# Will this change to a Trainium2 kernel pass its check?

The kernel runs 3 model parts in a row (internlm, longf, tinymoe) on the 8 cores of one Trainium2 chip. It is written with Tile and Bass and kept as a source tree under src/, which a build step joins into one file. The check builds it, runs it in the instruction-level simulator with the race detector on, and compares the outputs with a reference. The source before the change passes.

## The change

~~~diff
--- a/src/common/consts.py
+++ b/src/common/consts.py
@@ -1,8 +1,5 @@
 from src.common.types import ALU, BF16, CORES, F32, FREE, P
 MASKED = -(2.0**100)
-ROWS = P // CORES
-TILES = 4
-PAD = (TILES - 1) * ROWS
 def keep(nc, tile, columns, compare, base, step, fill):
     nc.gpsimd.affine_select(
         out=tile, in_=tile, pattern=[[columns, tile.shape[-1]]], compare_op=compare, fill=fill, base=base, channel_multiplier=step
@@ -16,11 +13,8 @@
         self.since = area.take("since", [P, P], BF16, "load-out")
         self.half = area.take("half", [P, 1], F32, "load-out")
         self.eighth = area.take("eighth", [P, P], BF16, "load-out")
-        self.owned = area.take("owned", [P, PAD + ROWS + PAD], BF16, "load-out")
         nc.gpsimd.memset(self.ident[:], 1.0)
         keep(nc, self.ident[:], -1, ALU.is_equal, 0, 1, 0.0)
-        nc.gpsimd.memset(self.owned[:], 0.0)
-        self.spread_owners(self.owned[:, PAD : PAD + ROWS])
         nc.gpsimd.memset(self.upto[:], 0.0)
         keep(nc, self.upto[:], -1, ALU.is_ge, 0, 1, MASKED)
         nc.gpsimd.memset(self.half[:], -0.5)
@@ -34,9 +28,6 @@
         rows = out.shape[-1]
         blocks = self.ident[: CORES * rows, : CORES * rows].rearrange("p (r t) -> p t r", t=rows)
         self.nc.vector.reduce_max(out, blocks, axis=FREE)
-    def owners(self, tile):
-        first = PAD - ROWS * tile
-        return self.owned[:, first : first + ROWS * TILES]
     def row(self, which, rows, width, matrix=None):
         return (matrix or self.ident)[0:rows, which : which + 1].to_broadcast([rows, width])
 
--- a/src/common/memory.py
+++ b/src/common/memory.py
@@ -3,9 +3,7 @@
 WEIGHTS2 = CONSTANTS_END
 X_OWN = WEIGHTS2 + 23_040
 Y_ALL = X_OWN + 2560
-PARTS = Y_ALL + 8192
-OWN_ROWS = PARTS + 6144
-BIASES = OWN_ROWS + 4096
+BIASES = Y_ALL + 5 * 4096
 WORK = BIASES + 1792
 WORK_END = END
 EARLY = C
--- a/src/common/program.py
+++ b/src/common/program.py
@@ -2,7 +2,7 @@
 from src.common.consts import Consts
 from src.common.order import Marks
 from src.common.stream import Stream
-CONSTANTS_END = SMALL + 1312
+CONSTANTS_END = SMALL + 1088
 class Program:
     def __init__(self, tc, ins, outs, stack):
         self.tc, self.nc, self.ins, self.outs = tc, tc.nc, ins, outs
--- a/src/common/stream.py
+++ b/src/common/stream.py
@@ -8,7 +8,7 @@
     src: Any
     queue: str = "sync"
 class Stream:
-    def __init__(self, tc, marks, ring=12, soft=5):
+    def __init__(self, tc, marks, ring=12, soft=3):
         self.tc, self.nc, self.marks, self.count = tc, tc.nc, marks, 0
         self.hard = cycle([tc.alloc_semaphore(f"stream_{n}") for n in range(ring)])
         self.soft = cycle([tc.alloc_semaphore(f"soft_{n}") for n in range(soft)])
--- a/src/longf/attention.py
+++ b/src/longf/attention.py
@@ -2,7 +2,7 @@
 from src.common.evac import copy
 from src.common.pe import chain, flip
 from src.common.softmax import softmax
-from src.common.types import BF16, CORES, F32, P
+from src.common.types import BF16, F32, P
 from src.longf.config import HEAD, HEADS, NEAR, NEAR_TILES, SCALE, TILES
 @dataclass(frozen=True)
 class Group:
@@ -54,9 +54,7 @@
         turned = plan.weighted[group][h]
         pairs = [(plan.qkv[:, key, at : at + HEAD], turned[:, n, : group.count]) for n, key in enumerate(group.keys)]
         chain(k.nc, sums[h * HEAD : (h + 1) * HEAD, :], pairs)
-    copy(k.nc, "act", out, sums[:] if group.count == NEAR else sums[:].rearrange("e (s t) -> e s t", s=CORES))
-def owned(plan, j):
-    return plan.mix[:].rearrange("e (s j t) -> e s j t", s=CORES, j=TILES)[:, :, j, :]
+    copy(k.nc, "act", out, sums[:])
 def gather_near(link, plan):
     link.gather(plan.near_mix_all[:], plan.near_mix[:], "R e t -> S e R t")
 def scatter_own(link, plan):
--- a/src/longf/config.py
+++ b/src/longf/config.py
@@ -9,7 +9,6 @@
 HIDDEN = 3072
 HIDDEN_STEPS = HIDDEN // 8 // 128
 OWN = TOKENS // 8
-ROWS_A_TILE = OWN // TILES
 HALF = WIDTH // 2
 SCALE = 0.125
 EPS = 1e-5
--- a/src/longf/loads.py
+++ b/src/longf/loads.py
@@ -2,7 +2,7 @@
 from src.common.first import arms
 from src.common.stream import Load
 from src.common.types import ENGINE, P
-from src.longf.config import HALF, HEAD, HEADS, NORMS, OWN, ROW_DOWN, ROW_NORMS, ROW_O, ROW_QKV, ROWS_A_TILE, TILES, WORKERS
+from src.longf.config import HALF, HEAD, HEADS, NORMS, OWN, ROW_DOWN, ROW_NORMS, ROW_O, ROW_QKV, WORKERS
 from src.longf.tokens import rows_of
 HEAD_COLUMNS = HEADS * HEAD
 def by_step(src):
@@ -27,9 +27,8 @@
         yield Load(tile, tile[:], by_step(k.ins[f"longf_{name}"][:, :]))
 def load_own_rows(k, plan, before):
     for rank, _ in arms(k.tc, ENGINE.SP):
-        for j in range(TILES):
-            rows = rows_of(before, j)[rank * ROWS_A_TILE : (rank + 1) * ROWS_A_TILE, :]
-            for h in range(2):
-                at = h * OWN + j * ROWS_A_TILE
-                k.nc.sync.dma_start(out=plan.x_own[at : at + ROWS_A_TILE, :], in_=rows[:, h * HALF : (h + 1) * HALF])
+        tile, first = divmod(rank * OWN, P)
+        rows = rows_of(before, tile)[first : first + OWN, :]
+        for h in range(2):
+            k.nc.sync.dma_start(out=plan.x_own[h * OWN : (h + 1) * OWN, :], in_=rows[:, h * HALF : (h + 1) * HALF])
 
--- a/src/longf/near.py
+++ b/src/longf/near.py
@@ -4,7 +4,7 @@
 from src.common.norms import row_stats, scale_and_shift, standardize
 from src.common.pe import chain, cut, flip
 from src.common.types import ALU, BF16, F32, FN, P
-from src.longf.config import EPS, HALF, HIDDEN_STEPS, NEAR, NEAR_OWN, NORMS, ROW_DOWN, ROW_NORMS, ROW_O, ROWS, STEPS, WIDTH, WINDOW, WORKERS
+from src.longf.config import EPS, HALF, HIDDEN_STEPS, NEAR, NEAR_OWN, ROW_DOWN, ROW_O, ROWS, STEPS, WIDTH, WINDOW, WORKERS
 from src.longf.params import norm_of
 from src.longf.tokens import rows_of
 HALVES = (slice(0, HALF), slice(HALF, WIDTH))
@@ -71,10 +71,4 @@
 def norm_sums(k, link, plan):
     norm_rows(k, plan, plan.near_rows[:], plan.near_sums)
     rows.gather(link, plan.near_out_rows[:], plan.near_rows[:])
-def keep_rows(k, plan, which):
-    source, op, name = ((plan.near_rows, ALU.mult, "g_m"), (plan.own_out, ALU.add, "b_m"))[which]
-    spread = [k.sums.take("spread", [NEAR_OWN, HALF], F32) for _ in range(2)]
-    wide_chain(k, spread, [(k.consts.row(ROW_NORMS + NORMS.index(name), ROWS, NEAR_OWN), plan.rows[:])], True, True)
-    for half, bank in zip(HALVES, spread):
-        k.nc.vector.tensor_tensor(plan.own_out[:, half], source[:, half], bank[:], op)
 
--- a/src/longf/own.py
+++ b/src/longf/own.py
@@ -1,23 +1,8 @@
 from src.common.evac import copy
-from src.common.norms import scale_and_shift, standardize_pairs
+from src.common.norms import add_parts, scale_and_shift, standardize_pairs
 from src.common.pe import chain, cut, flip
 from src.common.types import ALU, BF16, CORES, F32, FN, P
-from src.longf.config import (
-    EPS,
-    HALF,
-    HIDDEN_STEPS,
-    NORMS,
-    OWN,
-    ROW_DOWN,
-    ROW_NORMS,
-    ROW_O,
-    ROWS,
-    ROWS_A_TILE,
-    STEPS,
-    TILES,
-    TOKENS,
-    WORKERS,
-)
+from src.longf.config import EPS, HALF, HIDDEN_STEPS, NORMS, OWN, ROW_DOWN, ROW_NORMS, ROW_O, ROWS, STEPS, TOKENS, WORKERS
 from src.longf.params import norm_of, up_bias
 BLOCKS = HALF // P
 LAST = ("g_m", "b_m")
@@ -38,6 +23,7 @@
         gain, bias = norm_of(plan, "a", s)
         scale_and_shift(k.nc, ("dve", "act")[h], plan.midT[:, s, :], bank[:, b, h * OWN : (h + 1) * OWN], gain, bias)
     link.gather(plan.midT_all[:], plan.midT[:], "R p s t -> S p R s t")
+    k.nc.vector.tensor_single_scalar(plan.eighth[:], plan.params[:, 0:STEPS, ROW_DOWN], 1.0 / CORES, ALU.mult)
 def spread_norm(k, plan, n):
     out = k.sums.take("spread", [P, HALF], F32)
     for h in range(2):
@@ -47,40 +33,38 @@
 def lift(k, plan, f):
     bank = k.own.take("hidden2", [P, TOKENS], F32)
     chain(k.nc, bank[:], [(plan.w_up[:, s, f * P : (f + 1) * P], plan.midT_all[:, :, s, :]) for s in range(STEPS)])
-    out = plan.hidden[:, f, :].rearrange("p (j r t) -> p r j t", j=TILES, r=CORES)
-    tokens = bank[:].rearrange("p (r j t) -> p r j t", j=TILES, r=CORES)
-    k.nc.scalar.activation(out, tokens, FN.Gelu_apprx_tanh, bias=up_bias(plan, f))
-def lower(k, plan, j, h):
-    bank = k.own.take("down2", [P, HALF], F32)
-    tokens, columns = slice(j * P, (j + 1) * P), slice(h * HALF, (h + 1) * HALF)
-    chain(k.nc, bank[:], [(plan.hidden[:, f, tokens], plan.w_down[:, f, columns]) for f in range(HIDDEN_STEPS)])
-    copy(k.nc, ("act", "dve")[h], plan.part[:, j, columns], bank[:])
-def scatter_parts(link, plan, n):
-    tiles = slice(2 * n, 2 * n + 2)
-    link.scatter(plan.parts[n][:], plan.part[:, tiles, :], "R (S t) j c -> S (R t) j c", t=ROWS_A_TILE)
-def rows_of(plan, rank):
-    return plan.midT_all[:, rank].rearrange("p s t -> p (s t)")
+    k.nc.scalar.activation(plan.hidden[:, f, :], bank[:], FN.Gelu_apprx_tanh, bias=up_bias(plan, f))
+def lower(k, plan, s):
+    bank = k.own.take("down2", [P, TOKENS], F32)
+    chain(k.nc, bank[:], [(plan.w_down[:, f, s * P : (s + 1) * P], plan.hidden[:, f, :]) for f in range(HIDDEN_STEPS)])
+    sums, bias = bank[:].rearrange("p (r t) -> p r t", t=OWN), plan.eighth[:, s : s + 1]
+    part = plan.part[s // BLOCKS][:, :, s % BLOCKS, :]
+    if s % 2:
+        k.nc.scalar.activation(part, sums, FN.Identity, bias=bias)
+    else:
+        k.nc.vector.tensor_scalar_add(part, sums, bias)
+def scatter_parts(link, plan, h):
+    link.scatter(plan.parts[h][:], plan.part[h][:].rearrange("p r s t -> p r (s t)"), "R p S c -> S p R c")
+def add(k, plan):
+    for h in range(2):
+        out = plan.total[:, h * BLOCKS : (h + 1) * BLOCKS, :].rearrange("p s t -> p (s t)")
+        add_parts(k.nc, out, plan.parts[h][:])
 def finish(k, plan):
-    bank = k.lone.take("rows", [P, HALF], F32)
-    for h in range(2):
-        rows, columns = bank[h * OWN : (h + 1) * OWN, :], slice(h * HALF, (h + 1) * HALF)
-        for b in range(BLOCKS):
-            pair = (plan.midT[:, h * BLOCKS + b, :], k.consts.ident[:])
-            k.nc.tensor.matmul(rows[:, b * P : (b + 1) * P], lhsT=pair[0], rhs=pair[1], start=b == 0, stop=False, skip_group_check=True)
-        parts = [(k.consts.owners(j), plan.parts[j // 2][:, j % 2, columns]) for j in range(TILES)]
-        pairs = [(k.consts.row(ROW_DOWN, ROWS, OWN), plan.rows[:, columns]), *parts]
-        for n, (lhsT, rhs) in enumerate(pairs):
-            k.nc.tensor.matmul(rows, lhsT=lhsT, rhs=rhs, start=False, stop=n == len(pairs) - 1, skip_group_check=True)
-    standardize_pairs(k.nc, plan.wide[:], bank[:], EPS, plan.scratch.take(), k.consts.half[:])
-    for out, op, n in ((plan.wide[:], ALU.mult, 0), (rows_of(plan, 0), ALU.add, 1)):
-        k.nc.vector.tensor_tensor(out, plan.wide[:], plan.norms[:, n, :], op)
+    bank = k.lone.take("rows", [P, BLOCKS, P], F32)
+    for s in range(STEPS):
+        h, b = divmod(s, BLOCKS)
+        pairs = [(t[:, s, :], k.consts.ident[:]) for t in (plan.midT, plan.total)]
+        chain(k.nc, bank[h * OWN : (h + 1) * OWN, b, :], pairs)
+    standardize_pairs(k.nc, plan.wide[:], bank[:].rearrange("p b c -> p (b c)"), EPS, plan.scratch.take(), k.consts.half[:])
+    for out, op, n in ((plan.wide, ALU.mult, 0), (plan.y, ALU.add, 1)):
+        k.nc.vector.tensor_tensor(out[:], plan.wide[:], plan.norms[:, n, :], op)
 def send(link, plan):
-    plan.landed = link.to_first([plan.midT_all[:]], [(lambda rank: plan.midT_all[:, rank], plan.midT_all[:, 0])])
+    y = plan.y[:].rearrange("p (s t) -> p s t", s=STEPS)
+    plan.landed = link.to_first([plan.midT_all[:]], [(lambda rank: plan.midT_all[:, rank], y)])
 def store_output(k, plan):
-    tiles = k.outs[1][:, :].rearrange("(j r t) (h c) -> h j t r c", j=TILES, t=ROWS_A_TILE, h=2)
+    rows = k.outs[1][:, :].rearrange("(r t) (h c) -> h t r c", t=OWN, h=2)
     for h, queue in enumerate((k.nc.scalar, k.nc.sync)):
-        for j in range(TILES):
-            at = h * OWN + j * ROWS_A_TILE
-            mine = slice(at, at + ROWS_A_TILE)
-            queue.dma_start(out=tiles[h, j], in_=plan.midT_all[mine].rearrange("p r s t -> p r (s t)"))
+        half = slice(h * OWN, (h + 1) * OWN)
+        queue.dma_start(out=rows[h][:, 0, :], in_=plan.y[half, :])
+        queue.dma_start(out=rows[h][:, 1:, :], in_=plan.midT_all[half, 1:].rearrange("p r s t -> p r (s t)"))
 
--- a/src/longf/plan.py
+++ b/src/longf/plan.py
@@ -1,5 +1,5 @@
 from src.common.arena import D
-from src.common.memory import BIASES, EARLY, GATHERED, LATE, OWN_ROWS, PARTS, WEIGHTS2, WORK, WORK_END, X_OWN
+from src.common.memory import BIASES, EARLY, GATHERED, LATE, WEIGHTS2, WORK, WORK_END, X_OWN, Y_ALL
 from src.common.types import BF16, CORES, F32, P
 from src.longf.config import HALF, HEADS, HIDDEN_STEPS, NEAR, NEAR_OWN, NEAR_TILES, OWN, QKV, ROWS, STEPS, TILES, TOKENS, WIDTH
 class Plan:
@@ -26,11 +26,11 @@
         s = k.area(WORK, WORK_END - 1760)
         self.mix = s.take("mix2", [P, TOKENS], BF16, "attn2-ffn2")
         self.mix_all = s.take("mix2_all", [P, CORES, OWN], BF16, "attn2-ffn2")
+        self.near_wide = s.ring("near_wide", [NEAR, WIDTH], BF16, 1, "crit2")
         self.scored, self.weighted, self.flipped = {}, {}, {}
     def _near(self, k):
         s = k.area(LATE, LATE + 24_576)
         self.xT = s.ring("x2T", [P, STEPS, P], BF16, 2, "attn2-crit2")
-        self.near_wide = s.ring("near_wide", [NEAR, WIDTH], BF16, 1, "crit2")
         self.near_mix = s.take("near_mix", [P, NEAR], BF16, "attn2-crit2")
         self.near_mix_all = s.take("near_mix_all", [P, CORES, NEAR], BF16, "attn2-crit2")
         self.near_mask = s.take("near_mask", [NEAR, NEAR_TILES * P], BF16, "attn2-crit2")
@@ -38,26 +38,28 @@
         self.near_hidden = s.take("near_hidden", [P, HIDDEN_STEPS, NEAR], BF16, "crit2")
         self.near_midT = s.take("near_midT", [P, STEPS, NEAR], BF16, "crit2")
         self.near_parts = s.take("near_parts", [NEAR, WIDTH], BF16, "attn2-crit2")
+        self.near_rows = s.take("near_rows", [NEAR_OWN, WIDTH], BF16, "crit2")
         self.near_out_rows = s.take("near_out_rows", [NEAR, WIDTH], BF16, "attn2-crit2")
+        self.near_owners = s.take("near_owners", [NEAR, NEAR_OWN], BF16, "attn2-crit2")
         s = k.area(D + 1536, D + 3520)
-        self.near_owners = s.take("near_owners", [NEAR, NEAR_OWN], BF16, "attn2-out")
         self.norms = s.take("norms", [P, 2, HALF], BF16, "attn2-ffn2")
         self.params = s.take("params", [P, 2 * STEPS + 1, 8], F32, "attn2-ffn2")
-        s = k.area(WORK_END - 1760, WORK_END - 160)
+        s = k.area(WORK_END - 1760, WORK_END)
         self.scratch = s.ring("scratch2", [P, 24], F32, 2, "crit2-ffn2")
     def _own(self, k):
-        s = k.area(OWN_ROWS, BIASES)
-        self.near_rows = s.take("near_rows", [NEAR_OWN, WIDTH], BF16, "crit2-out")
-        self.own_out = s.take("own_out", [NEAR_OWN, WIDTH], BF16, "crit2-out")
+        s = k.area(X_OWN, Y_ALL)
+        self.total = s.take("total2", [P, STEPS, OWN], BF16, "ffn2")
         self.midT = s.take("mid2T", [P, STEPS, OWN], BF16, "ffn2")
         s = k.area(WEIGHTS2, WEIGHTS2 + 4608)
         self.hidden = s.take("hidden2", [P, HIDDEN_STEPS, TOKENS], BF16, "ffn2-out")
         self.wide = s.take("wide2", [P, HALF], BF16, "ffn2-out")
+        self.y = s.take("y2", [P, HALF], BF16, "ffn2-out")
         s = k.area(WEIGHTS2 + 4608, WEIGHTS2 + 13_824)
-        self.part = s.take("part2", [P, TILES, WIDTH], BF16, "moe")
+        self.part = [s.take("part2", [P, CORES, STEPS // 2, OWN], BF16, "moe") for _ in range(2)]
         s = k.area(GATHERED + 12_288, GATHERED + 20_480)
         self.midT_all = s.take("mid2T_all", [P, CORES, STEPS, OWN], BF16, "attn2-ffn2")
         self.x_own = s.take("x2_own", [P, HALF], BF16, "attn2-ffn2")
-        s = k.area(PARTS, OWN_ROWS)
-        self.parts = [s.take("parts2", [P, TILES // 2, WIDTH], BF16, "ffn2") for _ in range(TILES // 2)]
+        self.eighth = s.take("b_down_eighth", [P, STEPS], F32, "attn2-ffn2")
+        s = k.area(D + 28_672, D + 36_864)
+        self.parts = [s.take("parts2", [P, CORES, STEPS // 2 * OWN], BF16, "attn2-ffn2") for _ in range(2)]
 
--- a/src/schedule.py
+++ b/src/schedule.py
@@ -89,8 +89,6 @@
             lambda: near.lower(k, self.link, p),
             lambda: near.sum_parts(k, p),
             lambda: near.norm_sums(k, self.link, p),
-            lambda: near.keep_rows(k, p, 0),
-            lambda: near.keep_rows(k, p, 1),
         )
         near_attention = (
             lambda: attention2.score_heads(k, p, group),
@@ -104,6 +102,7 @@
             lambda: own.gather_mid(k, self.link, p),
             lambda: own.scatter_parts(self.link, p, 0),
             lambda: own.scatter_parts(self.link, p, 1),
+            lambda: own.add(k, p),
             lambda: own.finish(k, p),
             lambda: own.send(self.link, p),
         )
@@ -127,12 +126,12 @@
             "load_own": lambda: loads2.load_own_rows(k, p, self.one),
             "weigh2": lambda j: attention2.weigh(k, p, tile(j)),
             "flip_weights2": lambda j: attention2.flip_weights(k, p, tile(j)),
-            "mix2": lambda j: attention2.mix_values(k, p, tile(j), attention2.owned(p, j)),
+            "mix2": lambda j: attention2.mix_values(k, p, tile(j), p.mix[:, j * 128 : (j + 1) * 128]),
             "near_attend": lambda n: near_attention[n](),
             "near": lambda n: near_steps[n](),
             "own": lambda n: own_steps[n](),
             "own_lift": lambda f: own.lift(k, p, f),
-            "own_lower": lambda j: [own.lower(k, p, j, h) for h in range(2)],
+            "own_lower": lambda s: own.lower(k, p, s),
         }
     def tinymoe(self):
         k, p = self.k, self.three
@@ -150,8 +149,8 @@
                 self.sums = experts3.output_banks(k)
             experts3.lower(k, p, x, hidden[x], self.sums)
         last_steps = (
-            lambda: (output3.partial(k, p, self.sums), output3.scatter(self.link, p), output3.residual(k, p, self.two.own_out)),
-            lambda: output3.finish(k, self.link, p, self.two.near_owners[:]),
+            lambda: (output3.partial(k, p, self.sums), output3.scatter(self.link, p)),
+            lambda: output3.finish(k, self.link, p),
             lambda: self.link.collect(
                 [self.two.landed, p.landed],
                 lambda: (own.store_output(k, self.two), output3.store(k, p)),
--- a/src/score.py
+++ b/src/score.py
@@ -62,7 +62,7 @@
 load_lift = step("load_lift")
 load_lower = step("load_lower")
 INTERNLM = (
-    spread_gain(), wake(20), scale(0), flip(0), stats(0), load_biases(), load_rows(), load_lift(1, 0),
+    spread_gain(), wake(20), scale(0), flip(0), stats(0), load_biases(), load_rows(),
     project(0, 0), project(0, 1), scale(1), flip(1), stats(1), scale(2), project(0, 2), project(0, 3), turn(0), load_w_o(), stats(2),
     load_heads(), project(1, 0), project(1, 1), flip(2), project(1, 2), scale(3), flip_heads(0), weigh(0), project(1, 3),
     turn(1), stats(3),
@@ -78,18 +78,19 @@
 )
 LONGF = (
     near_attend(0), mix(4), near_attend(1), near(0), warm(2), near_attend(2), near_attend(3),
-    flip_rows(), weigh2(0), mark(2), load_small(), load_lift(0, 1, after=2), load_lift(1, 1), load_lower(0), near_out(4),
+    flip_rows(), weigh2(0), mark(2), load_small(), load_lift(0, 1, after=2), load_lift(1, after=2), near_out(4),
     near(1), far_out(3), near(2), far_out(2), near(3), near(4), near(5), near(6),
-    weigh2(1), far_out(4), merge_gains(), far_out(0),
-    near(7), near_out(0), near(8), mark_sent(3), flip2(3), project2(3), load_lift(2, after=3), flip_heads2(3), load_own(),
+    weigh2(1), merge_gains(), far_out(4),
+    near(7), far_out(0), near(8), mark_sent(3), flip2(3), project2(3), load_lower(0, after=3), load_lift(2), flip_heads2(3), near_out(0),
+    load_own(),
 )
 TINYMOE = (
     flip3(), keep3(), far_out(1), links(1), weigh2(2), lift(0, 0), flip_weights2(0), lift(0, 1), mix2(0), flip_weights2(1), weigh2(3),
     lift(0, 2), mix2(1), flip_weights2(2), lift(0, 3), mix2(2), flip_weights2(3), lift(1, 0), mix2(3), own(0), load_lower(1), load_lift(3),
-    load_lower(2), scales(), send_far(), near(9), lift(1, 1), lift(1, 2), near(10), factors(), gate(0), lift(1, 3), gate(1),
+    load_lower(2), scales(), send_far(), lift(1, 1), lift(1, 2), factors(), gate(0), lift(1, 3), gate(1),
     spread_norm(0), spread_norm(1), lower(0), lift(2, 0), lift(2, 1), own(1), lift(2, 2), lift(2, 3), own(2), mark_sent(6),
-    load_lift(4, after=6), load_lower(3), load_lower(4), gate(2), lower(1), expert(3), own_lift(0), own_lift(1), own_lift(2),
-    own_lower(0), own_lower(1), own(3), own_lower(2), own_lower(3), own(4),
-    store_near(1, 2, 3, 4), store_far(), expert(4), own(5), lower(4), finish(0), own(6), finish(1), finish(2),
+    load_lower(3, after=6), load_lift(4), load_lower(4), gate(2), lower(1), expert(3), lower(3), own_lift(0), own_lift(1), own_lift(2),
+    own_lower(0), own_lower(1), own_lower(2), own(3), own_lower(3), own_lower(4), own_lower(5), own(4),
+    store_near(1, 2, 3, 4), store_far(), lift(4), gate(4), own(5), lower(4), finish(0), own(6), own(7), finish(1), finish(2),
 )
 
--- a/src/tinymoe/config.py
+++ b/src/tinymoe/config.py
@@ -5,7 +5,7 @@
 HIDDEN = 512
 STEPS = WIDTH // 128
 HIDDEN_STEPS = HIDDEN // 128
-OWN = TOKENS // 8
+COLUMNS = WIDTH // 8
 BANK_COLUMNS = 512
 EPS = 1e-6
 
--- a/src/tinymoe/experts.py
+++ b/src/tinymoe/experts.py
@@ -1,6 +1,6 @@
 from src.common.pe import chain
 from src.common.types import ALU, F32, FN, P
-from src.tinymoe.config import BANK_COLUMNS, EXPERTS, HIDDEN_STEPS, STEPS, TOKENS, WIDTH
+from src.tinymoe.config import BANK_COLUMNS, EXPERTS, HIDDEN_STEPS, SOURCE_WIDTH, TOKENS, WIDTH
 from src.tinymoe.tokens import ORDER
 def lift_banks(k, count=2):
     return [k.lifts.take("lift", [P, HIDDEN_STEPS, TOKENS], F32) for _ in range(count)]
@@ -23,12 +23,21 @@
     nc.vector.tensor_tensor(hidden[:], gated[:], lifted[:], ALU.mult)
     return hidden
 def lower(k, plan, x, hidden, sums):
+    if x == EXPERTS - 1:
+        for c, bank in enumerate(sums):
+            residual(k, plan, c, bank)
     for c, bank in enumerate(sums):
         for f in range(HIDDEN_STEPS):
             columns = plan.down[x][:, f, c * BANK_COLUMNS : (c + 1) * BANK_COLUMNS]
             first, last = (x, f) == (0, 0), (x, f) == (EXPERTS - 1, HIDDEN_STEPS - 1)
             end = k.nc.tensor.matmul(bank[:], lhsT=hidden[:, f, :], rhs=columns, start=first, stop=last, skip_group_check=True)
     return end
+def residual(k, plan, c, bank):
+    for at in range(0, BANK_COLUMNS, 2 * P):
+        s = (c * BANK_COLUMNS + at) // (2 * P) % (SOURCE_WIDTH // (2 * P))
+        for b in range(2):
+            out = bank[:, at + b : at + 2 * P : 2]
+            k.nc.tensor.matmul(out, lhsT=plan.yT[:, 2 * s + b, :], rhs=k.consts.eighth[:], start=False, stop=False, skip_group_check=True)
 def output_banks(k):
     return [k.arena.psum("down3", [TOKENS, BANK_COLUMNS], F32, bank) for bank in (1, 6, 7)][: WIDTH // BANK_COLUMNS]
 
--- a/src/tinymoe/output.py
+++ b/src/tinymoe/output.py
@@ -1,32 +1,17 @@
-from src.common import rows
 from src.common.evac import copy
-from src.common.types import F32
-from src.tinymoe.config import BANK_COLUMNS, OWN, SOURCE_WIDTH, WIDTH
+from src.common.norms import add_parts
+from src.common.types import CORES
+from src.tinymoe.config import BANK_COLUMNS
 def partial(k, plan, sums):
     for c, bank in enumerate(sums):
         copy(k.nc, "act", plan.part[:, c * BANK_COLUMNS : (c + 1) * BANK_COLUMNS], bank[:])
 def scatter(link, plan):
-    rows.scatter(link, plan.parts[:], plan.part[:])
-def residual(k, plan, rows):
-    plan.totals = [k.arena.psum("total3", [OWN, BANK_COLUMNS], F32, bank) for bank in (1, 6, 7)]
-    for at in range(0, WIDTH, BANK_COLUMNS // 2):
-        c, n = divmod(at, BANK_COLUMNS)
-        source = rows[:, at % SOURCE_WIDTH : at % SOURCE_WIDTH + BANK_COLUMNS // 2]
-        out = plan.totals[c][:, n : n + BANK_COLUMNS // 2]
-        k.nc.tensor.matmul(out, lhsT=k.consts.ident[0:OWN, 0:OWN], rhs=source, start=n == 0, stop=False, skip_group_check=True)
-def finish(k, link, plan, owners):
-    mine = plan.y_all[0:OWN, :]
-    for c, total in enumerate(plan.totals):
-        columns = slice(c * BANK_COLUMNS, (c + 1) * BANK_COLUMNS)
-        k.nc.tensor.matmul(total[:], lhsT=owners, rhs=plan.parts[:, columns], start=False, stop=True, skip_group_check=True)
-        if c < len(plan.totals) - 1:
-            copy(k.nc, ("act", "dve")[c], mine[:, columns], total[:])
-            continue
-        half = BANK_COLUMNS // 2
-        for n, engine in enumerate(("act", "dve")):
-            some = slice(n * half, (n + 1) * half)
-            copy(k.nc, engine, mine[:, columns][:, some], total[:, some])
-    plan.landed = link.to_first([plan.y_all[:]], [(lambda rank: plan.y_all[rank * OWN : (rank + 1) * OWN, :], mine)])
+    link.scatter(plan.parts[:], plan.part[:], "R t (S c) -> S t R c")
+def finish(k, link, plan):
+    add_parts(k.nc, plan.total[:], plan.parts[:])
+    plan.landed = link.to_first([plan.y_all[:]], [(lambda rank: plan.y_all[:, rank, :], plan.total[:])])
 def store(k, plan):
-    k.nc.sync.dma_start(out=k.outs[2][:, :], in_=plan.y_all[:])
+    columns = k.outs[2][:, :].rearrange("t (r c) -> t r c", r=CORES)
+    k.nc.sync.dma_start(out=columns[:, 0, :], in_=plan.total[:])
+    k.nc.sync.dma_start(out=columns[:, 1:, :], in_=plan.y_all[:, 1:, :])
 
--- a/src/tinymoe/plan.py
+++ b/src/tinymoe/plan.py
@@ -1,7 +1,7 @@
 from src.common.arena import A, B, C, D
 from src.common.memory import GATHERED, WORK, WORK_END
-from src.common.types import BF16, F32, P
-from src.tinymoe.config import EXPERTS, HIDDEN, HIDDEN_STEPS, SOURCE_WIDTH, STEPS, TOKENS, WIDTH
+from src.common.types import BF16, CORES, F32, P
+from src.tinymoe.config import COLUMNS, EXPERTS, HIDDEN, HIDDEN_STEPS, SOURCE_WIDTH, STEPS, TOKENS, WIDTH
 MATRIX = 12_288
 PLACES = (
     (A, "attn1-moe", A + 2 * MATRIX, "attn2-moe"),
@@ -19,9 +19,9 @@
             self.up.append(a.sbuf("up", [P, STEPS, HIDDEN], BF16, lift + MATRIX, lift_life))
             self.down.append(a.sbuf("down", [P, HIDDEN_STEPS, WIDTH], BF16, lower, lower_life))
         s = k.area(WORK + 2048, WORK_END - 1760)
-        self.hT = s.take("hT", [P, STEPS, TOKENS], BF16, "moe-moe2")
         self.gated = s.ring("gated", [P, HIDDEN_STEPS, TOKENS], F32, 2, "moe-moe2")
         self.lifted = s.ring("lifted", [P, HIDDEN_STEPS, TOKENS], F32, 2, "moe-moe2")
+        self.hT = s.take("hT", [P, STEPS, TOKENS], BF16, "moe-moe2")
         self.root = s.take("root3", [P, TOKENS], F32, "moe-moe2")
         self.factor = s.take("factor", [P, EXPERTS, TOKENS], F32, "moe-moe2")
         source = SOURCE_WIDTH // P
@@ -33,12 +33,12 @@
         self.yT = d.take("yT", [P, source, TOKENS], BF16, "moe-moe2")
         self.squares = d.take("squares", [P, source, TOKENS], BF16, "moe")
         self.hidden = k.area(D, D + 1536).ring("hidden3", [P, HIDDEN_STEPS, TOKENS], BF16, 2, "moe-moe2")
-        s = k.area(WORK_END - 160, WORK_END)
         self.gain_raw = s.take("gain3", [P, STEPS // 2, 2], BF16, "attn2-moe2")
         self.merged = s.take("merged", [P, 2, STEPS], F32, "attn2-moe2")
         self.gates = s.take("gates", [TOKENS, EXPERTS], BF16, "attn2-moe2")
-        s = k.area(GATHERED + 4096, GATHERED + 12_288)
-        self.parts = s.take("parts3", [TOKENS, WIDTH], BF16, "ffn2-out")
-        self.y_all = s.take("y3_all", [TOKENS, WIDTH], BF16, "ffn2-out")
+        s = k.area(GATHERED, GATHERED + 10_240)
+        self.parts = s.take("parts3", [TOKENS, CORES, COLUMNS], BF16, "ffn2-out")
+        self.y_all = s.take("y3_all", [TOKENS, CORES, COLUMNS], BF16, "ffn2-out")
+        self.total = s.take("total3", [TOKENS, COLUMNS], BF16, "ffn2-out")
         self.part = a.sbuf("part3", [TOKENS, WIDTH], BF16, C, "moe2-out")
 
~~~

## Review

The diff places tiles by fixed offsets and life names such as attn2-ffn2 and moe2-out. How does src/common/memory.py set the constants GATHERED, LATE, WORK_END and EARLY that those areas start from?

~~~text
$ cat -n src/common/memory.py | sed -n '1,40p'
1	from src.common.arena import C, D, END
2	from src.common.program import CONSTANTS_END
3	WEIGHTS2 = CONSTANTS_END
4	X_OWN = WEIGHTS2 + 23_040
5	Y_ALL = X_OWN + 2560
6	PARTS = Y_ALL + 8192
7	OWN_ROWS = PARTS + 6144
8	BIASES = OWN_ROWS + 4096
9	WORK = BIASES + 1792
10	WORK_END = END
11	EARLY = C
12	LATE = C + 12_288
13	GATHERED = D + 8192
~~~

memory.py chains WEIGHTS2 to WORK from CONSTANTS_END, with WORK_END = END, EARLY = C, LATE = C + 12_288, GATHERED = D + 8192. What does src/common/arena.py give for A to D and END, and how does it order tiles that share bytes?

~~~text
$ cat -n src/common/arena.py | sed -n '1,64p'
1	from math import prod
2	from src.common.types import BYTES
3	SLOT = 36_864
4	A, B, C, D = (n * SLOT for n in range(4))
5	SMALL = 4 * SLOT
6	END = 212_800
7	BANK = 2048
8	PHASES = ("load", "attn1", "proj1", "attn2", "crit2", "ffn2", "moe", "moe2", "out")
9	def size_of(shape, dtype):
10	    return -(-prod(shape[1:]) * BYTES[dtype] // 32) * 32
11	class Arena:
12	    def __init__(self, tc, stack):
13	        self.pool = stack.enter_context(tc.sbuf_pool(name="arena", bufs=1))
14	        self.banks = stack.enter_context(tc.psum_pool(name="banks", bufs=1))
15	        self.spots = []
16	        self.count = 0
17	    def fresh(self, name):
18	        self.count += 1
19	        return f"{name}_{self.count}"
20	    def claim(self, name, at, size, life):
21	        first, last = (PHASES.index(x) for x in (life.split("-") * 2)[:2])
22	        assert at % 32 == 0 and at + size <= END, (name, at, size)
23	        for other, lo, hi, since, until in self.spots:
24	            clash = at < hi and lo < at + size and first <= until and since <= last
25	            assert not clash, f"{name} and {other} share bytes"
26	        self.spots.append((name, at, at + size, first, last))
27	    def put(self, name, shape, dtype, at):
28	        label = self.fresh(name)
29	        return self.pool.tile(list(shape), dtype, name=label, tag=label, offset=at)
30	    def sbuf(self, name, shape, dtype, at, life):
31	        self.claim(name, at, size_of(shape, dtype), life)
32	        return self.put(name, shape, dtype, at)
33	    def psum(self, name, shape, dtype, bank):
34	        assert bank + -(-prod(shape[1:]) * BYTES[dtype] // BANK) <= 8, name
35	        label = self.fresh(name)
36	        return self.banks.tile(list(shape), dtype, name=label, tag=label, offset=bank * BANK)
37	class Area:
38	    def __init__(self, arena, start, end):
39	        self.arena, self.at, self.end = arena, start, end
40	    def _room(self, name, shape, dtype, count=1):
41	        at = self.at
42	        self.at += size_of(shape, dtype) * count
43	        assert self.at <= self.end, f"{name} ends at {self.at}, past {self.end}"
44	        return at
45	    def take(self, name, shape, dtype, life):
46	        return self.arena.sbuf(name, shape, dtype, self._room(name, shape, dtype), life)
47	    def ring(self, name, shape, dtype, count, life):
48	        return Ring(self.arena, name, shape, dtype, self._room(name, shape, dtype, count), count, life)
49	class Banks:
50	    def __init__(self, arena, banks, width=1):
51	        self.arena, self.places, self.turn = arena, banks[::width], 0
52	    def take(self, name, shape, dtype):
53	        bank = self.places[self.turn % len(self.places)]
54	        self.turn += 1
55	        return self.arena.psum(name, shape, dtype, bank)
56	class Ring:
57	    def __init__(self, arena, name, shape, dtype, at, count, life):
58	        self.arena, self.name, self.shape, self.dtype, self.at, self.count, self.turn = arena, name, list(shape), dtype, at, count, 0
59	        self.size = size_of(shape, dtype)
60	        arena.claim(name, at, self.size * count, life)
61	    def take(self):
62	        at = self.at + self.size * (self.turn % self.count)
63	        self.turn += 1
64	        return self.arena.put(self.name, self.shape, self.dtype, at)
~~~

arena.py shows SLOT 36_864, A to D as multiples, END 212_800, and an assertion in claim over bytes and phases; real order between reused bytes is left to the pool. How does src/schedule.py create the plans, the link and the step tables?

~~~text
$ cat -n src/schedule.py | sed -n '1,80p'
1	from contextlib import ExitStack
2	from src import score
3	from src.common.exchange import exchange
4	from src.common.pe import keep_warm
5	from src.common.program import Program
6	from src.common.types import ENGINE, F32, P
7	from src.internlm import attention as attention1
8	from src.internlm import loads as loads1
9	from src.internlm import output as output1
10	from src.internlm import qkv as qkv1
11	from src.internlm import tokens as tokens1
12	from src.internlm.config import STEPS as STEPS1
13	from src.internlm.config import TILES as TILES1
14	from src.internlm.plan import Plan as Plan1
15	from src.longf import attention as attention2
16	from src.longf import loads as loads2
17	from src.longf import near, own
18	from src.longf import params as params2
19	from src.longf import qkv as qkv2
20	from src.longf import tokens as tokens2
21	from src.longf.plan import Plan as Plan2
22	from src.tinymoe import experts as experts3
23	from src.tinymoe import loads as loads3
24	from src.tinymoe import output as output3
25	from src.tinymoe import tokens as tokens3
26	from src.tinymoe.pipeline import Pipeline
27	from src.tinymoe.plan import Plan as Plan3
28	QUARTER = STEPS1 // 4
29	LATER_SENDS = 13
30	class Schedule:
31	    def __init__(self, k):
32	        self.k = k
33	        self.one, self.two, self.three = Plan1(k), Plan2(k), Plan3(k)
34	        self.links = ExitStack()
35	        self.link = self.mark = None
36	        self.steps = self.internlm() | self.longf() | self.tinymoe()
37	    def connect(self, outs, sends, stream=None, spare=0):
38	        self.links.close()
39	        self.link = self.links.enter_context(exchange(self.k.tc, outs, sends, stream, spare))
40	    def play(self, steps):
41	        for step in steps:
42	            self.mark = step.after
43	            self.steps[step.name](*step.numbers)
44	    def load(self, loads):
45	        self.k.stream.load(loads, self.mark)
46	    def begin(self):
47	        self.load(loads1.first_loads(self.k, self.one))
48	        self.core, self.pool_core = self.k.nc.sync.partition_id(), self.k.nc.gpsimd.partition_id()
49	        self.connect([t[:] for t in self.one.mix_all[:-1] + [self.one.y_near[i] for i in (1, 2, 3)]], 2 * TILES1 - 3, spare=LATER_SENDS)
50	    def internlm(self):
51	        k, p = self.k, self.one
52	        return {
53	            "load_w_o": lambda: self.load(loads1.output_loads(k, p, self.pool_core)),
54	            "stats": lambda i: tokens1.statistics(k, p, i, self.pool_core),
55	            "flip": lambda i: tokens1.flip_tokens(k, p, i),
56	            "spread_gain": lambda: tokens1.spread_gain(k, p),
57	            "scale": lambda i: tokens1.scale_tokens(k, p, i),
58	            "project": lambda i, q: qkv1.project(k, p, i, range(q * QUARTER, (q + 1) * QUARTER)),
59	            "turn": lambda i: qkv1.turn_heads(k, p, i),
60	            "flip_heads": lambda i: qkv1.flip_heads(k, p, i),
61	            "weigh": lambda i: attention1.weigh(k, p, i),
62	            "begin_weights": lambda i: attention1.begin_weights(k, p, i),
63	            "end_weights": lambda i: attention1.end_weights(k, p, i),
64	            "flip_weights": lambda i: attention1.flip_weights(k, p, i),
65	            "mix": lambda i: attention1.mix_values(k, self.link, p, i),
66	            "near_out": lambda i: output1.project_near(k, self.link, p, i),
67	            "far_out": lambda i: output1.project_far(k, p, i),
68	            "send_far": lambda: output1.send_far(self.link, p),
69	            "store_near": lambda *tiles: output1.store_near(k, p, tiles),
70	            "store_far": lambda: output1.store_far(k, self.link, p),
71	        }
72	    def longf(self):
73	        k, p = self.k, self.two
74	        def near_links():
75	            arrivals = (p.near_mix_all, p.near_parts, p.near_out_rows, self.one.mix_all[-1], self.one.y_near[4])
76	            self.connect([t[:] for t in arrivals], 5, "near")
77	        def last_links():
78	            arrivals = (p.mix_all, p.midT_all, *p.parts, self.three.parts, self.three.y_all)
79	            self.connect([*(t[:] for t in arrivals), self.one.far[:, :, :]], 8, "last")
80	        group = attention2.near_group()
~~~

schedule.py lines 77 to 79 hand mix_all, midT_all, parts, parts3, y_all and far to last_links with 8 sends, so those must be free on arrival. The diff lowers soft from 5 to 3, so how does src/common/stream.py reuse the soft semaphores, and what orders an increment against the next wait?

~~~text
$ cat -n src/common/stream.py | sed -n '1,23p'
1	from dataclasses import dataclass
2	from itertools import cycle, groupby
3	from typing import Any
4	@dataclass(frozen=True)
5	class Load:
6	    tile: Any
7	    out: Any
8	    src: Any
9	    queue: str = "sync"
10	class Stream:
11	    def __init__(self, tc, marks, ring=12, soft=5):
12	        self.tc, self.nc, self.marks, self.count = tc, tc.nc, marks, 0
13	        self.hard = cycle([tc.alloc_semaphore(f"stream_{n}") for n in range(ring)])
14	        self.soft = cycle([tc.alloc_semaphore(f"soft_{n}") for n in range(soft)])
15	    def load(self, loads, mark=None):
16	        for _, group in groupby(loads, key=lambda load: id(load.tile)):
17	            group = [(next(self.soft if load.queue == "gpsimd" else self.hard), load) for load in group]
18	            self.count += 1
19	            with self.tc.tile_critical(name=f"load_{self.count}", done={(sem, 16): [load.tile] for sem, load in group}):
20	                if mark is not None:
21	                    self.marks.hold(getattr(self.nc, group[0][1].queue), mark)
22	                for sem, load in group:
23	                    getattr(self.nc, load.queue).dma_start(out=load.out, in_=load.src).then_inc(sem, 16)
~~~

stream.py lines 15 to 23 draw one soft semaphore per gpsimd load, tied to its tile by done, with no wait for earlier use in view. Which loads in src/ use the gpsimd queue?

~~~text
$ grep -rnE 'gpsimd|Load\(|marks\.|stream\b' src
src/tinymoe/tokens.py:35:    nc.gpsimd.tensor_tensor(plan.scale[:], plan.scale[:], k.consts.half[:TOKENS, :], ALU.pow)
src/tinymoe/loads.py:1:from src.common.stream import Load
src/tinymoe/loads.py:5:    yield Load(plan.gates, plan.gates[:], k.ins["tinymoe_gates"][:, :])
src/tinymoe/loads.py:6:    yield Load(plan.gain_raw, plan.gain_raw[:], k.ins["tinymoe_g_m"][:].rearrange("(s p b) -> p s b", p=P, b=2), "gpsimd")
src/tinymoe/loads.py:11:        yield Load(tile, out[:, rows, :], src[:, rows, :])
src/schedule.py:37:    def connect(self, outs, sends, stream=None, spare=0):
src/schedule.py:39:        self.link = self.links.enter_context(exchange(self.k.tc, outs, sends, stream, spare))
src/schedule.py:45:        self.k.stream.load(loads, self.mark)
src/schedule.py:48:        self.core, self.pool_core = self.k.nc.sync.partition_id(), self.k.nc.gpsimd.partition_id()
src/schedule.py:111:            "mark": lambda n: k.marks.pass_by(k.nc.tensor, n),
src/schedule.py:112:            "mark_sent": lambda n: k.marks.pass_by(k.nc.gpsimd, n),
src/schedule.py:113:            "hold_sends": lambda n: k.marks.hold_sends(n),
src/internlm/tokens.py:25:    k.nc.gpsimd.tensor_copy(plan.x_near[:, i, :], plan.x[i][:, near_columns(core)])
src/internlm/tokens.py:26:    k.nc.gpsimd.tensor_copy(plan.x_far[:, i, :], plan.x[i][:, far_columns(core)])
src/internlm/loads.py:1:from src.common.stream import Load
src/internlm/loads.py:9:        yield Load(tile, tile[:], src[:, c * size : (c + 1) * size, :])
src/internlm/loads.py:13:        yield Load(tile, tile[:], k.ins[f"internlm_{name}"][rows, :].rearrange("(i p) e -> p i e", p=P))
src/internlm/loads.py:15:    x = [Load(plan.x[i], plan.x[i][:], k.ins["internlm_x"][i * P : (i + 1) * P, :]) for i in range(TILES)]
src/internlm/loads.py:16:    yield Load(plan.gain_row, plan.gain_row[:], k.ins["internlm_g_a"][:].unsqueeze(0), "scalar")
src/internlm/loads.py:28:        yield Load(tile, tile[:], src, "gpsimd")
src/common/stream.py:17:            group = [(next(self.soft if load.queue == "gpsimd" else self.hard), load) for load in group]
src/common/stream.py:21:                    self.marks.hold(getattr(self.nc, group[0][1].queue), mark)
src/common/order.py:11:            self.hold(self.tc.nc.gpsimd, n)
src/common/consts.py:7:    nc.gpsimd.affine_select(
src/common/consts.py:20:        nc.gpsimd.memset(self.ident[:], 1.0)
src/common/consts.py:22:        nc.gpsimd.memset(self.owned[:], 0.0)
src/common/consts.py:24:        nc.gpsimd.memset(self.upto[:], 0.0)
src/common/consts.py:26:        nc.gpsimd.memset(self.half[:], -0.5)
src/common/consts.py:27:        nc.gpsimd.memset(self.eighth[:], 1.0 / CORES)
src/common/consts.py:30:        self.nc.gpsimd.memset(self.one[:], 1.0)
src/common/consts.py:31:        self.nc.gpsimd.memset(self.since[:], 0.0)
src/common/exchange.py:23:def exchange(tc, outs, sends, stream=None, spare=0):
src/common/exchange.py:24:    with tc.collective(replica_groups=CHIP, shared_outs=outs, sems=sends + spare, stream=stream) as handle:
src/common/program.py:4:from src.common.stream import Stream
src/common/program.py:12:        self.stream = Stream(tc, self.marks)
src/common/norms.py:5:    nc.gpsimd.tensor_scalar_add(out, value, eps)
src/common/norms.py:6:    nc.gpsimd.tensor_tensor(out, out, half, ALU.pow)
src/common/norms.py:14:    nc.gpsimd.tensor_tensor(root, safe, half, ALU.pow)
src/common/norms.py:34:    nc.gpsimd.tensor_tensor(root, var, half, ALU.pow)
src/longf/near.py:14:        nc.gpsimd.memset(pick[:], 1.0)
(48 lines in all)
~~~

The list of 48 lines was cut at 40, but shows soft loads at src/internlm/loads.py line 28 and src/tinymoe/loads.py line 6. The open hazard is one soft semaphore with two loads in flight. Do pages in docs/ say how done counts on a semaphore add up when two critical sections name it?

~~~text
$ grep -rnE 'done=|tile_critical|shared_outs|wait_entry_barrier|same semaphore|reus.*semaphore' docs
(library or docs, not printed)
~~~

The grep pointed to docs/trainium-docs/programming-models/02-tile.md lines 118 to 160; line 147 shows that values count from a section's entry and that sections can share a semaphore. Does a later section wait for the earlier increment?

~~~text
$ cat -n docs/trainium-docs/programming-models/02-tile.md | sed -n '82,161p'
(library or docs, not printed)
~~~

Lines 147 and 157 of 02-tile.md settle the soft ring across sections: critical sections may share a semaphore listed in done=, and an increment of it is held back until the section before has reached its count, so sharing between sections can delay a load. Open now are the bytes: which tiles of src/internlm/plan.py, such as mix_all, lie in regions C and D, and until which phase do they live?

~~~text
$ cat -n src/internlm/plan.py | sed -n '1,52p'
1	from src.common.arena import A, B, C, D, Ring
2	from src.common.memory import GATHERED, WORK, WORK_END, X_OWN, Y_ALL
3	from src.common.types import BF16, CORES, F32, P
4	from src.internlm.config import ANGLE_PARTS, CHUNKS, FAR_COLUMNS, HEAD, NEAR_COLUMNS, PACK, QUERIES, STEPS, TILES, TURNED, WEIGHTS, WIDTH
5	class Plan:
6	    def __init__(self, k):
7	        a = k.arena
8	        tiles = range(TILES)
9	        self.x = [a.sbuf("x", [P, WIDTH], BF16, C + 4096 * i, "load-attn1") for i in tiles]
10	        size, at, self.w = STEPS // CHUNKS, C + 20_480, []
11	        for c in range(CHUNKS):
12	            self.w.append([])
13	            for name, width in WEIGHTS:
14	                self.w[c].append(a.sbuf(name, [P, size, width], BF16, at, "load-attn1"))
15	                at += size * width * 2
16	        self.xT = Ring(a, "xT", [P, STEPS, P], BF16, D, 2, "attn1")
17	        self.mix_all = [a.sbuf("mix_all", [P, CORES, QUERIES, P], BF16, GATHERED + 4096 * i, "load-proj1") for i in tiles]
18	        s = k.area(D + 28_672, D + 36_864)
19	        self.w_near = s.take("w_near", [P, CORES, QUERIES, NEAR_COLUMNS], BF16, "load-proj1")
20	        self.w_far = s.take("w_far", [P, CORES, QUERIES, FAR_COLUMNS], BF16, "load-proj1")
21	        self.y = Ring(a, "y", [P, NEAR_COLUMNS], BF16, B + 24_576, 3, "proj1-attn2")
22	        s = k.area(X_OWN, Y_ALL)
23	        self.x_near = s.take("x_near", [P, TILES, NEAR_COLUMNS], BF16, "load-proj1")
24	        self.x_far = s.take("x_far", [P, TILES, FAR_COLUMNS], BF16, "load-proj1")
25	        self.y_near = {
26	            i: a.sbuf("y_near", [P, CORES, NEAR_COLUMNS], BF16, Y_ALL + 1536 * (i - 1), "load-attn2") for i in tiles if i
27	        }
28	        self.y_far = a.sbuf("y_far", [P, PACK], BF16, Y_ALL + 6144, "load-attn2")
29	        self.far = k.nc.dram_tensor("far", [CORES, P, PACK], BF16)
30	        self.junk = Ring(a, "junk", [P, WIDTH], BF16, A + 24_576, 1, "load-attn1")
31	        self.xg = Ring(a, "xg", [P, WIDTH], BF16, A + 28_672, 2, "load-attn1")
32	        self.gain = a.sbuf("gain", [P, WIDTH], BF16, B + 25_600, "load-attn1")
33	        self.gain_row = a.sbuf("gain_row", [1, WIDTH], BF16, B + 29_696, "load")
34	        s = k.area(WORK, WORK_END)
35	        self.angles = [
36	            [s.take(name, [P, len(part), HEAD // 2], BF16, "load-attn1") for name in ("cos", "sin")] for part in ANGLE_PARTS
37	        ]
38	        self.root = s.take("root", [P, TILES], F32, "load-attn1")
39	        self.mean_square = s.take("mean_square", [P, TILES], F32, "load-attn1")
40	        self.raw = s.ring("raw", [P, TURNED, HEAD], BF16, 1, "attn1")
41	        self.qk = s.ring("qk", [P, TURNED, HEAD], BF16, 1, "attn1")
42	        self.part = s.ring("part", [P, 2, TURNED, HEAD], BF16, 1, "attn1")
43	        self.qkT = s.take("qkT", [P, TILES, TURNED, P], BF16, "attn1")
44	        self.v = s.take("v", [P, TILES, HEAD], BF16, "attn1")
45	        self.weights = s.ring("weights", [P, TILES, P], BF16, 2, "attn1")
46	        self.weightsT = s.ring("weightsT", [P, TILES, QUERIES, P], BF16, 1, "attn1")
47	        self.small = s.ring("small", [P, 4, QUERIES], F32, 4, "attn1")
48	        self.mix = s.ring("mix", [P, QUERIES, P], BF16, 3, "attn1")
49	        self.scaled, self.flipped, self.projected, self.heads, self.scored, self.weighted = {}, {}, {}, {}, {}, {}
50	    def angles_of(self, i):
51	        part = next(n for n, tiles in enumerate(ANGLE_PARTS) if i in tiles)
52	        return [t[:, i - ANGLE_PARTS[part][0], :] for t in self.angles[part]]
~~~

The plan and the diff show parts3 over mix_all, and parts2 over w_near and w_far. Play order decides those hazards. The smaller WORK area must hold the first model's tiles: which TILES, QUERIES, TURNED and HEAD does src/internlm/config.py give?

~~~text
$ cat -n src/internlm/config.py | sed -n '1,17p'
1	TOKENS = 640
2	WIDTH = 2048
3	TILES = TOKENS // 128
4	EPS = 1e-6
5	SCALE = 0.088388348
6	HEAD = 128
7	QUERIES = 2
8	STEPS = WIDTH // 128
9	TURNED = QUERIES + 1
10	QKV = (QUERIES + 2) * HEAD
11	WEIGHTS = (("w_q", QUERIES * HEAD), ("w_k", HEAD), ("w_v", HEAD))
12	CHUNKS = 2
13	ANGLE_PARTS = (range(1), range(1, TILES))
14	READ = 768
15	NEAR_COLUMNS = READ // 8
16	FAR_COLUMNS = (WIDTH - READ) // 8
17	PACK = TILES * FAR_COLUMNS + NEAR_COLUMNS
~~~

Read sizes sum to 16_320 bytes in the first model's WORK, against 212_800 - 196_416 = 16_384, so it fits. near_out(0) now follows load_lift(2); which tiles do near_out, far_out and send_far in src/internlm/output.py use, and which of them send?

~~~text
$ cat -n src/internlm/output.py | sed -n '1,46p'
1	from src.common.evac import copy
2	from src.common.first import on_first
3	from src.common.pe import chain
4	from src.common.types import CORES, ENGINE, F32, P
5	from src.internlm.config import FAR_COLUMNS, NEAR_COLUMNS, QUERIES, READ, TILES
6	def project_columns(k, banks, plan, i, w, x):
7	    out = banks.take("proj", [P, x.shape[-1]], F32)
8	    heads = [(plan.mix_all[i][:, r, g, :], w[:, r, g, :]) for r in range(CORES) for g in range(QUERIES)]
9	    chain(k.nc, out[:], [(k.consts.ident[:], x), *heads])
10	    return out
11	def own_far(plan, i):
12	    return plan.y_far[:, i * FAR_COLUMNS : (i + 1) * FAR_COLUMNS]
13	def own_first(plan):
14	    return plan.y_far[:, TILES * FAR_COLUMNS :]
15	def project_near(k, link, plan, i):
16	    out = project_columns(k, k.outputs, plan, i, plan.w_near, plan.x_near[:, i, :])
17	    if i == 0:
18	        copy(k.nc, "act", own_first(plan), out[:])
19	        return
20	    y = plan.y.take()
21	    copy(k.nc, "dve", y[:], out[:])
22	    link.gather(plan.y_near[i][:], y[:], "R t c -> S t R c")
23	def project_far(k, plan, i):
24	    out = project_columns(k, k.far, plan, i, plan.w_far, plan.x_far[:, i, :])
25	    copy(k.nc, "act", own_far(plan, i), out[:])
26	def send_far(link, plan):
27	    plan.landed = link.to_first([plan.far[:, :, :]], [(lambda rank: plan.far[rank, :, :], plan.y_far[:])])
28	def store_near(k, plan, tiles):
29	    def store():
30	        for i in tiles:
31	            rows = k.outs[0][i * P : (i + 1) * P, 0:READ]
32	            k.nc.sync.dma_start(out=rows, in_=plan.y_near[i][:].rearrange("t r c -> t (r c)"))
33	    on_first(k.tc, store)
34	def store_far(k, link, plan):
35	    out, far = k.outs[0], plan.far[1:, :, :].rearrange("r p c -> p r c")
36	    def others(rows, first, width):
37	        return rows[:, first + width : first + CORES * width].rearrange("t (r c) -> t r c", c=width)
38	    def store():
39	        own = plan.y_far[:, 0 : TILES * FAR_COLUMNS].rearrange("p (i c) -> p i c", i=TILES)
40	        k.nc.sync.dma_start(out=out[:, READ : READ + FAR_COLUMNS].rearrange("(i p) c -> p i c", p=P), in_=own)
41	        k.nc.sync.dma_start(out=out[0:P, 0:NEAR_COLUMNS], in_=own_first(plan))
42	        for i in range(TILES):
43	            rows = others(out[i * P : (i + 1) * P, :], READ, FAR_COLUMNS)
44	            k.nc.sync.dma_start(out=rows, in_=far[:, :, i * FAR_COLUMNS : (i + 1) * FAR_COLUMNS])
45	        k.nc.sync.dma_start(out=others(out[0:P, :], 0, NEAR_COLUMNS), in_=far[:, :, TILES * FAR_COLUMNS :])
46	    link.collect([plan.landed], store, ENGINE.SP)
~~~

near_out(0) copies to y_far without a send. Residuals now multiply yT by consts.eighth; is that matrix a diagonal of 1/8 in src/common/consts.py?

~~~text
$ cat -n src/common/consts.py | sed -n '1,41p'
1	from src.common.types import ALU, BF16, CORES, F32, FREE, P
2	MASKED = -(2.0**100)
3	ROWS = P // CORES
4	TILES = 4
5	PAD = (TILES - 1) * ROWS
6	def keep(nc, tile, columns, compare, base, step, fill):
7	    nc.gpsimd.affine_select(
8	        out=tile, in_=tile, pattern=[[columns, tile.shape[-1]]], compare_op=compare, fill=fill, base=base, channel_multiplier=step
9	    )
10	class Consts:
11	    def __init__(self, nc, area):
12	        self.nc = nc
13	        self.ident = area.take("ident", [P, P], BF16, "load-out")
14	        self.one = area.take("one", [P, 1], BF16, "load-out")
15	        self.upto = area.take("upto", [P, P], BF16, "load-out")
16	        self.since = area.take("since", [P, P], BF16, "load-out")
17	        self.half = area.take("half", [P, 1], F32, "load-out")
18	        self.eighth = area.take("eighth", [P, P], BF16, "load-out")
19	        self.owned = area.take("owned", [P, PAD + ROWS + PAD], BF16, "load-out")
20	        nc.gpsimd.memset(self.ident[:], 1.0)
21	        keep(nc, self.ident[:], -1, ALU.is_equal, 0, 1, 0.0)
22	        nc.gpsimd.memset(self.owned[:], 0.0)
23	        self.spread_owners(self.owned[:, PAD : PAD + ROWS])
24	        nc.gpsimd.memset(self.upto[:], 0.0)
25	        keep(nc, self.upto[:], -1, ALU.is_ge, 0, 1, MASKED)
26	        nc.gpsimd.memset(self.half[:], -0.5)
27	        nc.gpsimd.memset(self.eighth[:], 1.0 / CORES)
28	        keep(nc, self.eighth[:], -1, ALU.is_equal, 0, 1, 0.0)
29	    def late(self):
30	        self.nc.gpsimd.memset(self.one[:], 1.0)
31	        self.nc.gpsimd.memset(self.since[:], 0.0)
32	        keep(self.nc, self.since[:], 1, ALU.is_ge, 0, -1, MASKED)
33	    def spread_owners(self, out):
34	        rows = out.shape[-1]
35	        blocks = self.ident[: CORES * rows, : CORES * rows].rearrange("p (r t) -> p t r", t=rows)
36	        self.nc.vector.reduce_max(out, blocks, axis=FREE)
37	    def owners(self, tile):
38	        first = PAD - ROWS * tile
39	        return self.owned[:, first : first + ROWS * TILES]
40	    def row(self, which, rows, width, matrix=None):
41	        return (matrix or self.ident)[0:rows, which : which + 1].to_broadcast([rows, width])
~~~

eighth is a diagonal of 1/8. How does add_parts in src/common/norms.py sum the eight slices, and on which engine?

~~~text
$ cat -n src/common/norms.py | sed -n '1,41p'
1	from src.common.types import ALU, FN
2	def mean_square(nc, out, row, width, junk):
3	    nc.scalar.activation(junk, row, FN.Square, scale=width**-0.5, accum_out=out)
4	def inverse_root(nc, out, value, eps, half):
5	    nc.gpsimd.tensor_scalar_add(out, value, eps)
6	    nc.gpsimd.tensor_tensor(out, out, half, ALU.pow)
7	def row_stats(nc, out, pieces, scratch):
8	    for n, piece in enumerate(pieces):
9	        nc.vector.bn_stats(scratch[:, 6 * n : 6 * n + 6], piece)
10	    nc.vector.bn_aggr(out, scratch[:, : 6 * len(pieces)])
11	def standardize(nc, outs, halves, mine, eps, scratch, half):
12	    safe, root, shift = (scratch[:, n : n + 1] for n in range(3))
13	    nc.vector.tensor_scalar_add(safe, mine[:, 1:2], eps)
14	    nc.gpsimd.tensor_tensor(root, safe, half, ALU.pow)
15	    nc.vector.scalar_tensor_tensor(shift, mine[:, 0:1], -1.0, root, ALU.mult, ALU.mult)
16	    nc.scalar.activation(outs[0], halves[0], FN.Identity, bias=shift, scale=root)
17	    nc.vector.tensor_scalar(outs[1], halves[1], scalar1=root, scalar2=shift, op0=ALU.mult, op1=ALU.add)
18	def scale_and_shift(nc, engine, out, src, gain, bias):
19	    if engine == "act":
20	        nc.scalar.activation(out, src, FN.Identity, bias=bias, scale=gain)
21	    else:
22	        nc.vector.tensor_scalar(out, src, scalar1=gain, scalar2=bias, op0=ALU.mult, op1=ALU.add)
23	def standardize_pairs(nc, out, z, eps, scratch, half):
24	    stats, mine, other, total = scratch[:, 0:6], scratch[:, 6:8], scratch[:, 8:10], scratch[:, 10:12]
25	    gap, square, var, root, mean, shift = (scratch[:, n : n + 1] for n in range(12, 18))
26	    row_stats(nc, mine, [z], stats)
27	    nc.vector.tensor_copy(other[0:64, :], mine[64:128, :])
28	    nc.vector.tensor_copy(other[64:128, :], mine[0:64, :])
29	    nc.vector.tensor_tensor(total, mine, other, ALU.add)
30	    nc.vector.tensor_tensor(gap, mine[:, 0:1], other[:, 0:1], ALU.subtract)
31	    nc.vector.scalar_tensor_tensor(square, gap, 0.25, gap, ALU.mult, ALU.mult)
32	    nc.vector.scalar_tensor_tensor(var, total[:, 1:2], 0.5, square, ALU.mult, ALU.add)
33	    nc.vector.tensor_scalar_add(var, var, eps)
34	    nc.gpsimd.tensor_tensor(root, var, half, ALU.pow)
35	    nc.vector.tensor_single_scalar(mean, total[:, 0:1], 0.5, ALU.mult)
36	    nc.vector.scalar_tensor_tensor(shift, mean, -1.0, root, ALU.mult, ALU.mult)
37	    nc.scalar.activation(out, z, FN.Identity, bias=shift, scale=root)
38	def add_parts(nc, out, parts):
39	    nc.vector.tensor_tensor(parts[:, 0:4, :], parts[:, 0:4, :], parts[:, 4:8, :], ALU.add)
40	    nc.vector.tensor_tensor(parts[:, 0:2, :], parts[:, 0:2, :], parts[:, 2:4, :], ALU.add)
41	    nc.vector.tensor_tensor(out, parts[:, 0, :], parts[:, 1, :], ALU.add)
~~~

add_parts in norms.py lines 38 to 41 folds eight slices on the vector engine. Which result does the check give?

## Verdict

1. The change moves tiles, sums parts with add_parts, sends y2 and total3 instead of slot 0, cuts soft to 3 and reorders loads.
2. Soft ring: the soft loads now take three semaphores in turn. For a semaphore listed in done=, 02-tile.md lines 147 and 157 let sections share it and hold an increment back until the section before has reached its count. Closed.
3. Bytes: WORK becomes 196_416, leaving 16_384 up to END 212_800; the first model's tiles sum to 16_320. Closed.
4. parts3 lies on mix_all, parts2 on w_near and w_far. near_out(0), far_out(0) and far_out(1) precede links(1), whose shared_outs name these arrivals. Closed by the score.
5. near_out(0), now after load_lift(2), does not send (output.py lines 17 to 19). Closed.
6. Values: eighth is diagonal. BF16 rounding in add_parts weighs most, likely within tolerance.

Forecast: passes.

## The check

~~~text
tile_stack_internlm_longf_tinymoe.py: 40 modules, 1489 lines
Relative error of output 0 in the simulator: 3.708e-03
Relative error of output 1 in the simulator: 7.028e-03
Relative error of output 2 in the simulator: 7.950e-03
1 passed
~~~

## What the pass rests on

The check passed with errors of 3.7e-03, 7.0e-03 and 8.0e-03, which leaves the causes unproven. program.py line 27 in src/ keeps k.own off banks 1, 6 and 7 of down3. Which lines in src/ take from k.own, or place a tile on down3 or those banks?

~~~text
$ grep -rnE 'k\.own\.|down3|self\.own\b|Banks\(self\.arena' src
src/tinymoe/experts.py:42:    return [k.arena.psum("down3", [TOKENS, BANK_COLUMNS], F32, bank) for bank in (1, 6, 7)][: WIDTH // BANK_COLUMNS]
src/common/program.py:13:        self.flips = Banks(self.arena, [0, 1])
src/common/program.py:14:        self.spread = Banks(self.arena, [2, 3, 4, 5])
src/common/program.py:15:        self.pairs = Banks(self.arena, [2, 3])
src/common/program.py:16:        self.wide = Banks(self.arena, [2, 3, 4, 5], width=2)
src/common/program.py:17:        self.turns = Banks(self.arena, [5, 4])
src/common/program.py:18:        self.mixes = Banks(self.arena, [5])
src/common/program.py:19:        self.heads = Banks(self.arena, [6, 7])
src/common/program.py:20:        self.outputs = Banks(self.arena, [7])
src/common/program.py:21:        self.far = Banks(self.arena, [6, 7])
src/common/program.py:22:        self.near = Banks(self.arena, [2, 3])
src/common/program.py:23:        self.scores = Banks(self.arena, [4, 5, 0, 1, 4, 5, 4, 5, 4, 5])
src/common/program.py:24:        self.sums = Banks(self.arena, [6, 7])
src/common/program.py:25:        self.lifts = Banks(self.arena, [2, 3, 4, 5])
src/common/program.py:26:        self.lone = Banks(self.arena, [0])
src/common/program.py:27:        self.own = Banks(self.arena, [0, 4, 5])
src/longf/own.py:34:    bank = k.own.take("hidden2", [P, TOKENS], F32)
src/longf/own.py:38:    bank = k.own.take("down2", [P, TOKENS], F32)
src/build.py:67:        self.own = bound(n for n in self.tree.body if n not in self.drop)
src/build.py:71:        if name in self.own:
src/build.py:93:            if not local(n.id) and (n.id in self.own or n.id in self.names):
src/build.py:110:        if isinstance(n, (ast.FunctionDef, ast.AsyncFunctionDef, ast.ClassDef)) and not local(n.name) and n.name in self.own:
~~~

The order of lower(0), own_lift, own_lower, lower(4) and finish(0) decides whether down3 is still open when k.own is taken; what does the changed src/score.py show on those lines?

~~~text
$ grep -rnE 'own_lift\(|own_lower\(|lower\(0\)|finish\(0\)|load_lower\(4\)' src/score.py
91:    spread_norm(0), spread_norm(1), lower(0), lift(2, 0), lift(2, 1), own(1), lift(2, 2), lift(2, 3), own(2), mark_sent(6),
92:    load_lower(3, after=6), load_lift(4), load_lower(4), gate(2), lower(1), expert(3), lower(3), own_lift(0), own_lift(1), own_lift(2),
93:    own_lower(0), own_lower(1), own_lower(2), own(3), own_lower(3), own_lower(4), own_lower(5), own(4),
94:    store_near(1, 2, 3, 4), store_far(), lift(4), gate(4), own(5), lower(4), finish(0), own(6), own(7), finish(1), finish(2),
~~~

Lines 34 and 38 of own.py take from k.own, and score.py lines 91 to 94 put every own_lift and own_lower between lower(0), which opens down3, and finish(0), which reads it out. With bank 6 in place of bank 5, does the build still find an order?

The choice of banks 0, 4 and 5 for k.own keeps hidden2 and down2 off banks 1, 6 and 7, where down3 stays open from lower(0) until finish(0). With bank 6 instead of 5, the third take, own_lift(2), must wait for the release of down3, which comes with the copy in finish(0). That copy needs lower(4), which stands behind own_lift(2) on the matrix engine. Tile's scheduler should find this cycle at the build and report a deadlock on a tile slot.

~~~diff
--- a/src/common/program.py
+++ b/src/common/program.py
@@ -24,7 +24,7 @@
         self.sums = Banks(self.arena, [6, 7])
         self.lifts = Banks(self.arena, [2, 3, 4, 5])
         self.lone = Banks(self.arena, [0])
-        self.own = Banks(self.arena, [0, 4, 5])
+        self.own = Banks(self.arena, [0, 4, 6])
     def area(self, start=CONSTANTS_END, end=END):
         return Area(self.arena, start, end)
 
~~~

Likely a deadlock at the build: the scheduler should report that a tile slot is never freed, with hidden2 at own_lift(2) waiting for the release of down3 in bank 6; the simulator should not run.

~~~text
tile_stack_internlm_longf_tinymoe.py: 40 modules, 1489 lines
E   concourse.bass_interp.DeadlockException: Deadlock detected!
E   Tile hidden2_343_2766 (needed by I-2767, InstMatmult from src/common/pe.py:6) is waiting for a slot of tag 'hidden2_343' (without tag= or offset=, a tile's tag is its name) of pool 'banks' (bufs=1); live tiles on the bytes of that tag's free slots: down3_326_2409.
E   If tiles on the same bytes must be live at the same time, give one of them other bytes, for example with offset= or a larger ring window.
Core 0 deadlocked waiting for tile slot hidden2_343_2766 (space=PSUM, bytes=262144, tag=Some("hidden2_343_banks_100")) in I-2767
(cores stuck: [0]; every core's waits and its program are in check.log)
1 failed
~~~

## Why

In src/common/program.py, k.own rotates over PSUM banks 0, 4 and 5, which the change leaves as they were; src/longf/own.py takes hidden2 and down2 from it, and src/tinymoe/experts.py puts down3 in banks 1, 6 and 7. src/score.py writes each own_lift and own_lower after lower(0), which starts down3, and before finish(0), which copies it out. With bank 6 in place of bank 5, Tile's scheduler stopped at the build: hidden2 waited for a slot on the bytes of the live down3, while lower(4) and finish(0) are written after own_lift(2). The soft ring of 3, the moved SBUF tiles and the reordered loads were not varied singly.

In these runs, hidden2 and down2 on banks that down3 did not hold passed, and hidden2 on a bank that down3 still held deadlocked at the build.

Read before the verdict: src/common/memory.py:1-40, src/common/arena.py:1-64, src/schedule.py:1-80, src/common/stream.py:1-23, docs/trainium-docs/programming-models/02-tile.md:82-161, src/internlm/plan.py:1-52, src/internlm/config.py:1-17, src/internlm/output.py:1-46, src/common/consts.py:1-41, src/common/norms.py:1-41.
